# Will this change to a Trainium2 kernel pass its check?

The kernel runs 3 model parts in a row (olmo, olmoed, whisper) on the 8 cores of one Trainium2 chip. It is written with Tile and Bass and kept as a source tree under src/, which a build step joins into one file. The check builds it, runs it in the instruction-level simulator with the race detector on, and compares the outputs with a reference. The source before the change passes.

## The change

~~~diff
--- a/src/olmo/stages.py
+++ b/src/olmo/stages.py
@@ -131,7 +131,7 @@
     down_units(k, 1, (6, 7), copies(k, "ADAD"))
     return k.ex.let_go(*(t[0:1, 0:1] for t in k.part[0]))
 def first_rows(k, next_x):
-    k.fill.emit(4)
+    k.fill.emit(5)
     square_rows(k, fold_partials(k, 0, 1), 0)
     own_sums(k, 0, 0)
     own_rows(k, 0)
--- a/src/olmoed/down.py
+++ b/src/olmoed/down.py
@@ -36,14 +36,14 @@
         copy(out=k.y[:, HALF * n : HALF * (n + 1)], in_=ps_y[n][:])
 def last_expert_by_token(k):
     nc, s = k.nc, slice(CAP * (XC - 1), CAP * XC)
-    rows = k.tile("last_rows", [128, 4, 128], area="tail")
+    rows = k.tile("last_rows", [128, 4, 128], area="tail", at=0)
     blocks = [k.hid_all[:, TEAM - 1, 128 * i + s.start : 128 * (i + 1)] for i in range(4)]
     transposed(k, rows[s], k.turn([128, 4, 128], BF)[s], blocks, nc.vector.tensor_copy)
     yield
     ps = k.turn([128, 4, T])
     for i in range(4):
         nc.tensor.matmul(ps[:, i], lhsT=rows[s, i], rhs=k.put[s, TEAM - 1], start=True, stop=True)
-    out = k.tile("last_by_token", [128, 4, T], area="tail")
+    out = k.tile("last_by_token", [128, 4, T], area="tail", at=1)
     nc.scalar.copy(out=out[:], in_=ps[:])
     yield out
 def expert_rows(k, ps, r, x, i):
--- a/src/olmoed/experts.py
+++ b/src/olmoed/experts.py
@@ -21,7 +21,7 @@
 def token_rms(k):
     nc = k.nc
     k.tile("rstd2", [T, 1], F32, "slots")
-    sum_squares(k, k.rstd2[:], k.x2, k.tile("sq_junk2", [T, D], area="tail")[:])
+    sum_squares(k, k.rstd2[:], k.x2, k.tile("sq_junk2", [T, D], area="tail", at=0)[:])
     inv_rms(k, k.rstd2[:], k.rstd2[:], EPS, 1.0 / D)
     nc.scalar.preload_act_table_set("silu_and_others")
     nc.scalar.copy(out=k.tile("x2_cols", [T, DT], area="cols")[:], in_=k.x2[:, of_member(k, DT, TEAM)])
--- a/src/olmoed/loads.py
+++ b/src/olmoed/loads.py
@@ -30,9 +30,10 @@
         loads += block_loads(k, tiles, src, *GATE_UP_AT[name, c][e], 4)
         k.w |= {(name, e, 2 * c + h): getattr(k, t) for h, t in enumerate(tiles)}
     return loads
-def down_loads(k):
+def down_loads(k, xs):
     loads = []
-    for x, (area, at) in enumerate(DOWN_AT):
+    for x in xs:
+        area, at = DOWN_AT[x]
         src = by_partition(k.ins["w_down"][x])
         n = 4 if x < XT - 1 else 2
         for i in range(0, 4, n):
@@ -52,7 +53,8 @@
 def attention_loads(k):
     return [x for n in ("w_q", "w_k", "w_v") for x in head_loads(k, n)] + out_loads(k)
 def expert_loads(k):
-    return gate_up_loads(k, 0, "w_gate") + gate_up_loads(k, 0, "w_up") + gate_up_loads(k, 1, "w_gate", (0, 1))
+    loads = gate_up_loads(k, 0, "w_gate") + gate_up_loads(k, 0, "w_up") + gate_up_loads(k, 1, "w_gate", (0, 1))
+    return loads[:13], loads[13:]
 def late_expert_loads(k):
     return gate_up_loads(k, 1, "w_gate", (2, 3)) + gate_up_loads(k, 1, "w_up")
 
--- a/src/olmoed/plan.py
+++ b/src/olmoed/plan.py
@@ -13,10 +13,11 @@
     "xT": Span("turn", 0, 4),
     "junk": Span("turn", 12, 4),
     "rows": Span("turn", 20, 4),
-    "hidden": Span("turn", 0, 12, over=("xT",)),
-    "over_a": Span("turn", 12, over=("junk", "rows")),
+    "hidden": Span("turn", 0, 8, over=("xT",)),
+    "over_a": Span("mid", 0, 20, over=("mid", "early")),
     "over_c": Span("turn", 0, 12, over=("xT", "hidden")),
-    "tail": Span("turn", 12, over=("junk", "rows", "over_a")),
+    "tail": Span("turn", 8, 4, over=("over_c", "hidden")),
+    "turn": Span("turn", 12, over=("junk", "rows")),
     "x": Span("rest", 0, 4),
     "slots": Span("rest", 22.5, 3.5),
     "out": Span("rest", 26, 4),
@@ -30,7 +31,7 @@
     ("w_gate", 1): (("mid", 16), ("mid", 24), ("high", 0), ("high", 8)),
     ("w_up", 1): (("high", 16), ("high", 24), ("mid", 0), ("mid", 8)),
 }
-DOWN_AT = [("low", 4 * x) for x in range(16)]
+DOWN_AT = [("turn", 4 * x) for x in range(5)] + [("low", 4 * x) for x in range(11)]
 TURN = (0, 1, 2, 3, 4)
 BANK = {"warm": 5, "sums0": 6, "sums1": 7}
 def receive(k, before):
--- a/src/olmoed/stages.py
+++ b/src/olmoed/stages.py
@@ -3,7 +3,7 @@
 from src.olmoed.attention import (
     attend, norm_factors, raw_scores, rotation_tables, row_sum, send_row_sums, turn_heads, value_rows,
 )
-from src.olmoed.config import DC, F, T
+from src.olmoed.config import DC, F, T, XT
 from src.olmoed.constants import own_tokens, spread_expert_gain, spread_gates, spread_input_gain
 from src.olmoed.experts import exchange_hidden, gate_up_half, gather_tokens, hidden, token_rms
 from src.olmoed.loads import down_loads
@@ -36,13 +36,14 @@
     keep_warm(k, 8, "warm")
     attend(k)
 def partial_rows(k):
-    send_partial_rows(k)
+    return send_partial_rows(k)
+def routing(k):
     spread_gates(k)
     spread_expert_gain(k)
     assign_slots(k)
     slots_on_partitions(k)
     count_tokens(k)
-    keep_warm(k, 12, "warm")
+    keep_warm(k, 6, "warm")
 def finished_rows(k):
     send_residual_rows(k)
 def experts(k):
@@ -52,7 +53,7 @@
     k.ps_g, k.ps_u = k.turn([128, F]), k.turn([128, F])
     k.ps_last = [k.turn([128, F // 2]) for _ in range(2)]
     gate_up_half(k, 0)
-    k.stream(down_loads(k))
+    k.stream(down_loads(k, range(5, XT)))
     slot_scales(k)
     gate_up_half(k, 1, wait=WAIT_UP)
     hidden(k)
--- a/src/schedule.py
+++ b/src/schedule.py
@@ -14,32 +14,38 @@
 from src.whisper import plan as whisper_plan
 from src.whisper import stages as whisper_stages
 from src.whisper.config import T as TEXT
+from src.whisper.masks import masks_on_pool
 def run(olmo, olmoed, whisper):
     olmoed.tile("x", [P, D], area="x")
-    run_olmo(olmo, olmoed)
+    run_olmo(olmo, olmoed, whisper)
     run_olmoed(olmo, olmoed, whisper)
     run_whisper(olmo, olmoed, whisper)
-def run_olmo(olmo, olmoed):
+def run_olmo(olmo, olmoed, whisper):
     with olmo.ex.phase(olmo_plan.PHASE, [*olmo_plan.PHASE.tiles(olmo), olmoed.x]):
         olmo_stages.start(olmo)
         olmo_stages.queries_keys_values(olmo)
         olmo_stages.attention(olmo)
         olmo_stages.output_projection(olmo)
         olmoed_constants(olmoed)
-        olmoed.stream([olmoed_loads.small_load(olmoed), *olmoed_loads.attention_loads(olmoed)])
+        heads = olmoed_loads.attention_loads(olmoed)
+        olmoed.stream([olmoed_loads.small_load(olmoed), *heads[:4]])
         olmo_stages.hidden(olmo)
-        loads = olmoed_loads.expert_loads(olmoed)
-        olmoed.stream(loads[:3])
-        olmo_stages.first_sums(olmo)
+        sent = olmo_stages.first_sums(olmo)
+        olmoed.stream(heads[4:6], behind=sent)
         sent = olmo_stages.first_rows(olmo, olmoed.x)
-        olmoed.stream(loads[3:], behind=sent)
+        early, late = olmoed_loads.expert_loads(olmoed)
+        olmoed.stream(heads[6:] + early, behind=sent)
         olmoed_plan.receive(olmoed, olmo)
         olmoed_stages.prepare(olmoed)
         olmoed_stages.attention(olmoed)
-        olmoed_stages.partial_rows(olmoed)
+        sent = olmoed_stages.partial_rows(olmoed)
+        olmoed.stream(late, behind=sent)
+        olmoed_stages.routing(olmoed)
         olmoed.stream(olmoed_loads.late_expert_loads(olmoed))
         olmoed_stages.finished_rows(olmoed)
         olmo_stages.last_rows(olmo)
+        olmoed.stream(olmoed_loads.down_loads(olmoed, range(5)))
+        masks_on_pool(whisper)
         olmoed_stages.experts(olmoed)
 def run_olmoed(olmo, olmoed, whisper):
     overflow(olmoed)
@@ -55,11 +61,11 @@
         *_, first = add_halves(olmoed, olmoed.halves, whisper.x, range(3), slice(0, TEXT))
         whisper.stream(whisper_loads.input_loads(whisper), behind=first)
         sums_to_rank0(olmoed, olmoed.y, olmoed.halves, TEXT)
-    add_halves(olmoed, olmoed.halves, whisper.x, (3,), slice(0, TEXT))
-    add_halves(olmoed, olmoed.halves, whisper.x, range(4), slice(TEXT, P))
 def run_whisper(olmo, olmoed, whisper):
     with whisper.ex.phase(whisper_plan.PHASE, whisper_stages.receive_buffers(whisper)):
         whisper_stages.self_attention_half(whisper)
+        add_halves(olmoed, olmoed.halves, whisper.x, (3,), slice(0, TEXT))
+        add_halves(olmoed, olmoed.halves, whisper.x, range(4), slice(TEXT, P))
         whisper_stages.cross_attention_half(whisper)
         whisper_stages.last_norm(whisper)
         stores = [
--- a/src/whisper/stages.py
+++ b/src/whisper/stages.py
@@ -6,7 +6,7 @@
 from src.whisper.cross_kv import CrossKV
 from src.whisper.layernorm import ln_gathered, ln_input
 from src.whisper.loads import down_loads, query_loads, value_loads
-from src.whisper.masks import build_perm, copy_x_own, fills_on_pool, finish_masks, masks_on_pool
+from src.whisper.masks import build_perm, copy_x_own, fills_on_pool, finish_masks
 from src.whisper.mlp import mlp
 from src.whisper.plan import PHASE, PLAN
 from src.whisper.self_attn import project_qkv, self_attention, self_output
@@ -21,15 +21,14 @@
     return shared
 def prepare(k):
     k.maps("gates")
-    masks_on_pool(k)
     vector_tiles(k)
     k.side = Side(k, "const")
     build_perm(k)
     finish_masks(k)
 def start(k):
     k.fill = Fill()
+    k.gb_a = gain_bias_evac(k, "a", gain_bias_rows(k, "a", "k0"))[0]
     keep_warm(k, PLAN["warm0"], "S1")
-    k.gb_a = gain_bias_evac(k, "a", gain_bias_rows(k, "a", "k0"))[0]
 def self_attention_half(k):
     hT = ln_input(k)
     copy_x_own(k)
~~~

## Review

The change moves spans in the plan of olmoed. Which spans, offsets and tiles does src/olmoed/plan.py set before the change, and how does its receive function hand memory over?

~~~text
$ cat -n src/olmoed/plan.py | sed -n '1,80p'
1	from src.common.arena import Span
2	from src.common.exchange import Phase
3	from src.common.isa import CORES
4	from src.olmo.plan import flat
5	from src.olmoed.config import DT, F, T, TEAM
6	AREAS = {
7	    "low": Span("low"),
8	    "mid": Span("mid"),
9	    "attn": Span("high"),
10	    "high": Span("high", over=("attn",)),
11	    "const": Span("const", 5.75, 2.25),
12	    "early": Span("mid", 0, 16, over=("mid",)),
13	    "xT": Span("turn", 0, 4),
14	    "junk": Span("turn", 12, 4),
15	    "rows": Span("turn", 20, 4),
16	    "hidden": Span("turn", 0, 12, over=("xT",)),
17	    "over_a": Span("turn", 12, over=("junk", "rows")),
18	    "over_c": Span("turn", 0, 12, over=("xT", "hidden")),
19	    "tail": Span("turn", 12, over=("junk", "rows", "over_a")),
20	    "x": Span("rest", 0, 4),
21	    "slots": Span("rest", 22.5, 3.5),
22	    "out": Span("rest", 26, 4),
23	    "over_b": Span("rest", 26, 12.75, over=("out",)),
24	    "late": Span("rest", 26, 12.75, over=("out", "over_b")),
25	    "cols": Span("rest", 38.75, 1),
26	}
27	GATE_UP_AT = {
28	    ("w_gate", 0): [("low", 8 * e) for e in range(4)],
29	    ("w_up", 0): [("low", 32 + 8 * e) for e in range(4)],
30	    ("w_gate", 1): (("mid", 16), ("mid", 24), ("high", 0), ("high", 8)),
31	    ("w_up", 1): (("high", 16), ("high", 24), ("mid", 0), ("mid", 8)),
32	}
33	DOWN_AT = [("low", 4 * x) for x in range(16)]
34	TURN = (0, 1, 2, 3, 4)
35	BANK = {"warm": 5, "sums0": 6, "sums1": 7}
36	def receive(k, before):
37	    k.st_every = before.ssq_all[0 : 2 * CORES]
38	    k.parts, k.x2, k.x2_tile = flat(before.y_all1), flat(before.y_all0), before.y_all0
39	    k.hid_all = k.parts.rearrange("p (r f) -> p r f", r=TEAM)
40	OVERFLOW = Phase("over_c", {"over_every": ([128, CORES, F],)}, sets=("over",))
41	SUMS = Phase("hidden", {"halves": ([T, CORES, DT],)}, sets=("y", "y_rest"))
~~~

The plan sets "hidden" as turn 0 to 12, "tail" and "over_a" from turn 12, and all down weights in "low". How does src/common/arena.py turn a Span with over, and a tile with at, into bytes?

~~~text
$ cat -n src/common/arena.py | sed -n '1,54p'
1	from itertools import combinations, cycle
2	from typing import NamedTuple
3	from concourse import mybir
4	from src.common.isa import BF, F32, PSUM
5	KIB = 1024
6	ZONES = {"low": (0, 64), "mid": (64, 32), "high": (96, 32), "turn": (128, 32), "const": (160, 8), "rest": (168, 39.75)}
7	BANK_BYTES = 2048
8	class Span(NamedTuple):
9	    zone: str
10	    lo: float = 0
11	    size: float | None = None
12	    over: tuple = ()
13	    def range(self):
14	        start, whole = ZONES[self.zone]
15	        first = int((start + self.lo) * KIB)
16	        return first, first + int((whole - self.lo if self.size is None else self.size) * KIB)
17	def check_areas(layer, spans):
18	    for m, n in combinations(spans, 2):
19	        (a, b), (c, d) = spans[m].range(), spans[n].range()
20	        assert b <= c or d <= a or m in spans[n].over or n in spans[m].over, f"{layer}: areas {m} and {n} share bytes"
21	class Area:
22	    def __init__(self, pool, name, span):
23	        self.pool, self.name, self.places = pool, name, {}
24	        self.lo, self.hi = span.range()
25	        self.next = self.lo
26	    def tile(self, name, shape, dtype=BF, at=None):
27	        size = mybir.dt.size(dtype)
28	        for n in shape[1:]:
29	            size *= n
30	        size = -(-size // 32) * 32
31	        if at is not None:
32	            offset = self.lo + int(at * KIB)
33	        else:
34	            offset, room = self.places.setdefault(name, (self.next, size))
35	            assert size <= room, f"{name}: the first tile of this name was smaller"
36	            self.next = max(self.next, offset + room)
37	        assert self.lo <= offset and offset + size <= self.hi, f"{name}: area {self.name} is {offset + size - self.hi} bytes too small"
38	        return self.pool.tile(shape, dtype, name=name, tag=f"{name}_{offset}", offset=offset)
39	class Arena:
40	    def __init__(self, tc, stack):
41	        self.sbuf = stack.enter_context(tc.tile_pool(name="arena", bufs=1))
42	        self.psum = stack.enter_context(tc.tile_pool(name="banks", bufs=1, space=PSUM))
43	    def areas(self, layer, spans):
44	        check_areas(layer, spans)
45	        return {name: Area(self.sbuf, f"{layer}.{name}", span) for name, span in spans.items()}
46	    def bank(self, i, shape, dtype=F32, name="ps"):
47	        return self.psum.tile(shape, dtype, name=f"{name}_b{i}", tag=f"{name}_b{i}", offset=BANK_BYTES * i)
48	class Banks:
49	    def __init__(self, arena, names, turn):
50	        self.arena, self.names, self.turn = arena, names, cycle(turn)
51	    def tile(self, at, shape, dtype=F32, name="ps"):
52	        return self.arena.bank(self.names.get(at, at), shape, dtype, name)
53	    def next(self, shape, dtype=F32):
54	        return self.arena.bank(next(self.turn), shape, dtype)
~~~

Arena spans are asserted for overlap and size, and the pool places tiles at fixed offsets. What order does the schedule before the change give to the loads, the sums and the stages of the three layers?

~~~text
$ cat -n src/schedule.py | sed -n '1,72p'
1	from src.common.handover import add_halves, store, store_slots, sums_to_all, sums_to_rank0
2	from src.common.isa import P
3	from src.common.order import follow
4	from src.olmo import plan as olmo_plan
5	from src.olmo import stages as olmo_stages
6	from src.olmo.config import D
7	from src.olmoed import loads as olmoed_loads
8	from src.olmoed import plan as olmoed_plan
9	from src.olmoed import stages as olmoed_stages
10	from src.olmoed.constants import constants as olmoed_constants
11	from src.olmoed.down import down
12	from src.olmoed.overflow import overflow
13	from src.whisper import loads as whisper_loads
14	from src.whisper import plan as whisper_plan
15	from src.whisper import stages as whisper_stages
16	from src.whisper.config import T as TEXT
17	def run(olmo, olmoed, whisper):
18	    olmoed.tile("x", [P, D], area="x")
19	    run_olmo(olmo, olmoed)
20	    run_olmoed(olmo, olmoed, whisper)
21	    run_whisper(olmo, olmoed, whisper)
22	def run_olmo(olmo, olmoed):
23	    with olmo.ex.phase(olmo_plan.PHASE, [*olmo_plan.PHASE.tiles(olmo), olmoed.x]):
24	        olmo_stages.start(olmo)
25	        olmo_stages.queries_keys_values(olmo)
26	        olmo_stages.attention(olmo)
27	        olmo_stages.output_projection(olmo)
28	        olmoed_constants(olmoed)
29	        olmoed.stream([olmoed_loads.small_load(olmoed), *olmoed_loads.attention_loads(olmoed)])
30	        olmo_stages.hidden(olmo)
31	        loads = olmoed_loads.expert_loads(olmoed)
32	        olmoed.stream(loads[:3])
33	        olmo_stages.first_sums(olmo)
34	        sent = olmo_stages.first_rows(olmo, olmoed.x)
35	        olmoed.stream(loads[3:], behind=sent)
36	        olmoed_plan.receive(olmoed, olmo)
37	        olmoed_stages.prepare(olmoed)
38	        olmoed_stages.attention(olmoed)
39	        olmoed_stages.partial_rows(olmoed)
40	        olmoed.stream(olmoed_loads.late_expert_loads(olmoed))
41	        olmoed_stages.finished_rows(olmoed)
42	        olmo_stages.last_rows(olmo)
43	        olmoed_stages.experts(olmoed)
44	def run_olmoed(olmo, olmoed, whisper):
45	    overflow(olmoed)
46	    shared = olmoed_plan.SUMS.tiles(olmoed)
47	    olmoed.nc.gpsimd.memset(olmoed.halves[TEXT:, 1:], 0.0)
48	    with olmoed.ex.phase(olmoed_plan.SUMS, shared):
49	        whisper_stages.prepare(whisper)
50	        whisper.stream(whisper_loads.first_loads(whisper))
51	        down(olmoed)
52	        sums_to_all(olmoed, olmoed.y, olmoed.halves, TEXT)
53	        whisper_stages.start(whisper)
54	        whisper.tile("x", [P, D], area="x")
55	        *_, first = add_halves(olmoed, olmoed.halves, whisper.x, range(3), slice(0, TEXT))
56	        whisper.stream(whisper_loads.input_loads(whisper), behind=first)
57	        sums_to_rank0(olmoed, olmoed.y, olmoed.halves, TEXT)
58	    add_halves(olmoed, olmoed.halves, whisper.x, (3,), slice(0, TEXT))
59	    add_halves(olmoed, olmoed.halves, whisper.x, range(4), slice(TEXT, P))
60	def run_whisper(olmo, olmoed, whisper):
61	    with whisper.ex.phase(whisper_plan.PHASE, whisper_stages.receive_buffers(whisper)):
62	        whisper_stages.self_attention_half(whisper)
63	        whisper_stages.cross_attention_half(whisper)
64	        whisper_stages.last_norm(whisper)
65	        stores = [
66	            store(olmo, olmo.out[0:P, :], olmoed.x[:], whisper.nc.sync),
67	            store_slots(olmo, olmo.out[P:, :], olmo.out_all, whisper.nc.sync),
68	            store(olmoed, olmoed.out[:, :], whisper.x[:], whisper.nc.sync),
69	        ]
70	        follow(whisper.tc, stores[0].ins, whisper.gates["ln_m"], "stores behind an exchange")
71	        whisper_stages.last_product(whisper)
72	    store(whisper, whisper.out[:, :], whisper.recf[:].rearrange("t r c -> t (r c)"), whisper.nc.sync)
~~~

The schedule reads "halves" after the SUMS phase closes, and the change moves those reads into the whisper phase. What do add_halves, sums_to_all and sums_to_rank0 read, write and return?

~~~text
$ cat -n src/common/handover.py | sed -n '1,16p'
1	from src.common.isa import ALU, CORES
2	def rows_to_all(k, rows, x):
3	    k.ex.swap(x[:], rows, "x", repeat="R (t b) c -> S (R t) (b c)", sizes={"b": 8})
4	def sums_to_all(k, y, halves, rows):
5	    k.ex.swap(halves[0:rows], y[0:rows], "y", repeat="R p f -> S p R f")
6	def sums_to_rank0(k, y, halves, rows):
7	    k.nc.gpsimd.tensor_copy(halves[rows:, 0], y[rows:])
8	    k.ex.to_rank0(halves[rows:], "y_rest")
9	def add_halves(k, halves, x, ms, rows):
10	    die, w = CORES // 2, halves.shape[2]
11	    add = lambda m: k.nc.vector.tensor_tensor(out=x[rows, w * m : w * (m + 1)], in0=halves[rows, m], in1=halves[rows, die + m], op=ALU.add)
12	    return [add(m) for m in ms]
13	def store_slots(k, out, slots, queue=None):
14	    return store(k, out.rearrange("(r t) (b c) -> (t b) r c", r=CORES, b=8), slots, queue)
15	def store(k, out, rows, queue=None):
16	    return (queue or k.nc.scalar).dma_start(out=out, in_=rows)
~~~

add_halves reads "halves". Which zones do the whisper areas and receive buffers take, and do any lie on turn 0 to 32, low or mid?

~~~text
$ cat -n src/whisper/plan.py | sed -n '1,40p'
1	from src.common.arena import Span
2	from src.common.exchange import Phase
3	from src.common.isa import F32
4	from src.whisper.config import COLS, GH, HALF, PAD, T
5	AREAS = {
6	    "early": Span("mid", 0, 64),
7	    "later": Span("low"),
8	    "act": Span("turn", 12),
9	    "act_m": Span("turn", 0, 8),
10	    "x": Span("turn", 8, 4),
11	    "const": Span("rest", 4, 4),
12	    "act_c": Span("rest", 8, 14),
13	    "recv": Span("rest", 23.75),
14	}
15	EARLY = ("w_k", "w_v", "w_q", "w_ck", "w_cq", "w_o")
16	BANK = {"k0": 0, "k1": 1, "k2": 2, "t0": 3, "S0": 4, "S0a": 4, "S0b": 5, "S1": 6, "S1a": 6, "S1b": 7}
17	PHASE = Phase(
18	    "recv",
19	    {
20	        **{name: ([128, n * (8 * HALF + PAD)],) for name, n in (("recs_f", 3), ("recmA", 1), ("recmB", 2))},
21	        "rec1": ([T, 8, 86], F32),
22	        "mrec": ([T, GH], F32),
23	        "orec": ([128, GH, HALF],),
24	        "rec2": ([T, 8, 86], F32),
25	        "recd0": ([T, 8, COLS // 2],),
26	        "recd1": ([T, 8, COLS // 2],),
27	        "recf": ([T, 8, COLS],),
28	    },
29	    sets=("mix", "x1", "maxima", "outputs", "mixA", "mixB", "x2", "down0", "down1", "rows"),
30	)
31	PLAN = {
32	    "warm0": 26, "warm_a": 3, "qkvw": 4, "e3w": 14, "e4w": 17, "e5w": 2, "ln_m": 4,
33	    "e1": 14, "e2": 18, "ln_c": 3, "cq": 2, "per_pair": 2,
34	    "rescale_at": 5,
35	    "piece": 1280,
36	    "kv_order": "T00 T01 T10 T11 T20 T21 K00 T30 K01 T31 K02 K03 T40 K04 T41 K05 K06 T50 K07 T51 K08 K09 "
37	                "K10 K11 K12 K13 K14 K15 K16 K17 K18 K19 H0 H2 H4 H6 H8 "
38	                "V00 V01 V10 V11 V20 V21 V30 V31 V40 V41 V50 V51",
39	    "v_evac": "AAADDD",
40	}
~~~

Self attention now starts ahead of the last reads of "halves". Which steps do prepare, start and self_attention_half of whisper call, and in which order?

~~~text
$ cat -n src/whisper/stages.py | sed -n '1,57p'
1	from src.common.order import Fill
2	from src.common.place import Side
3	from src.common.products import keep_warm
4	from src.whisper.config import HALF, T
5	from src.whisper.cross_attn import cross_attention, cross_maxima, cross_output, cross_queries
6	from src.whisper.cross_kv import CrossKV
7	from src.whisper.layernorm import ln_gathered, ln_input
8	from src.whisper.loads import down_loads, query_loads, value_loads
9	from src.whisper.masks import build_perm, copy_x_own, fills_on_pool, finish_masks, masks_on_pool
10	from src.whisper.mlp import mlp
11	from src.whisper.plan import PHASE, PLAN
12	from src.whisper.self_attn import project_qkv, self_attention, self_output
13	from src.whisper.vectors import gain_bias_evac, gain_bias_rows, vector_tiles
14	def receive_buffers(k):
15	    shared = PHASE.tiles(k)
16	    for t, n in ((k.recs_f, 3), (k.recmA, 1), (k.recmB, 2)):
17	        k.nc.gpsimd.memset(t[:, 8 * n * HALF:], 0.0)
18	    k.recs = k.recs_f[:, 0:24 * HALF].rearrange("p (r c) -> p r c", r=8)
19	    k.recd = (k.recd0[:], k.recd1[:])
20	    k.nc.gpsimd.memset(k.recf[:, 1:], 0.0)
21	    return shared
22	def prepare(k):
23	    k.maps("gates")
24	    masks_on_pool(k)
25	    vector_tiles(k)
26	    k.side = Side(k, "const")
27	    build_perm(k)
28	    finish_masks(k)
29	def start(k):
30	    k.fill = Fill()
31	    keep_warm(k, PLAN["warm0"], "S1")
32	    k.gb_a = gain_bias_evac(k, "a", gain_bias_rows(k, "a", "k0"))[0]
33	def self_attention_half(k):
34	    hT = ln_input(k)
35	    copy_x_own(k)
36	    fills_on_pool(k)
37	    k.kv = CrossKV(k)
38	    keep_warm(k, PLAN["warm_a"], "S1")
39	    qkv = project_qkv(k, hT)
40	    keep_warm(k, PLAN["qkvw"], "S1", 256)
41	    self_attention(k, *qkv)
42	    k.stream(query_loads(k), behind=k.gates["mix"])
43	    k.fill.emit(PLAN["e1"])
44	    self_output(k)
45	    k.fill.emit(PLAN["e2"])
46	def cross_attention_half(k):
47	    hT = ln_gathered(k, k.rec1, k.gb_c, k.perm[:], "c")
48	    k.stream(value_loads(k), behind=k.gates["ln_c"])
49	    cross_queries(k, hT)
50	    diag = cross_maxima(k)
51	    k.stream(down_loads(k), behind=k.gates["maxima"])
52	    cross_attention(k, diag)
53	    cross_output(k)
54	def last_norm(k):
55	    k.hT_m = ln_gathered(k, k.rec2, k.gb_m, k.c.ident[0:T, 0:T], "m")
56	def last_product(k):
57	    mlp(k, k.hT_m)
~~~

Whisper "act_m" lies over the bytes of "halves", whose last adds now come later. Which lines in all of src/ allocate in "act_m", "act", "over", "own" and similar named areas, and where is k.x read?

~~~text
$ grep -rnE '"act_m"|area="(act|over|own|ys?|part|x|sums|rest)"|k\.x[^0-9a-zA-Z_]|norm_tiles|area=f' src
src/olmoed/outproj.py:12:    terms = [(t[:].rearrange("p a i -> p (a i)"), src) for t, src in ((k.own, k.x), (k.rowsel, k.parts))]
src/olmoed/qkv.py:9:        transposes(k, ps, [k.x[:, 1024 * (q // 2) + 4 * (q % 2) + j : 1024 * (q // 2 + 1) : 8] for j in range(4)])
src/olmoed/qkv.py:13:    sum_squares(k, k.rstd[:], k.x[:], k.tile("sq_junk", [T, D], area="junk")[:])
src/whisper/cross_attn.py:88:    oth, own = k.tile("oth", [128, GH, HALF], area="act"), k.tile("own", [128, GH, HALF], F32, "act")
src/whisper/cross_attn.py:121:    nc.vector.tensor_tensor(k.tile("x2", [T, COLS], F32, "act_m")[:], yps[0:T, 0:COLS], k.x1r[:], ALU.add)
src/whisper/masks.py:14:    g.memset(k.tile("QBs", [128, 3, 2, HALF], area="act")[:], 0.0)
src/whisper/masks.py:15:    k.tile("mix", [128, HALF, 3], area="act")
src/whisper/masks.py:16:    k.tile("mixA", [128, HALF], area="act")
src/whisper/masks.py:17:    g.memset(k.tile("mixB", [128, HALF, 2], area="act")[64:128, :, 1:2], 0.0)
src/whisper/masks.py:18:    g.memset(k.tile("QBf", [128, 6 * T + PAD], area="act")[:], 0.0)
src/whisper/masks.py:31:    k.nc.scalar.copy(k.tile("x_own", [T, COLS], area="act")[:], k.x[0:T, own(k, COLS)])
src/whisper/plan.py:9:    "act_m": Span("turn", 0, 8),
src/whisper/self_attn.py:18:    kT = k.tile("kT", [128, 3, T], area="act")
src/whisper/self_attn.py:19:    v = k.tile("v", [T, GH + 1, 64], area="act")
src/whisper/self_attn.py:32:    d = k.tile(name, [n, GH, n], area="act")
src/whisper/self_attn.py:57:    pT = k.tile("pT_s", [T, GH, HALF], area="act")
src/whisper/self_attn.py:82:    x1 = k.tile("x1", [T, COLS], F32, "act_m")
src/whisper/layernorm.py:14:    flat = k.tile("hT_" + tag, [128, KT * T + PAD], area="act_m" if tag == "m" else "act")
src/whisper/layernorm.py:34:    v, x = k.nc.vector, k.x[0:T, 0:D]
src/whisper/layernorm.py:40:    h = k.tile("h_a", [T, D], area="act")
src/whisper/layernorm.py:44:    pay = k.tile("pay_" + tag, [T, 86], F32, "act_m")
src/whisper/layernorm.py:50:    xb, rest = k.tile("xb_" + tag, [T, COLS], area="act_m"), k.tile("xr_" + tag, [T, COLS], F32, "act_m")
src/whisper/layernorm.py:60:    h = k.tile("h_" + tag, [T, D], area="act_m" if tag == "m" else "act")
src/schedule.py:18:    olmoed.tile("x", [P, D], area="x")
src/schedule.py:54:        whisper.tile("x", [P, D], area="x")
src/olmo/stages.py:28:    k.tile("qT", [P, H, T], area="over", at=8)
src/olmo/stages.py:29:    k.tile("kT", [P, H, T], area="over", at=9)
src/olmo/stages.py:92:    k.tile("x2T", [P, KT, T], area="over", at=0)
src/olmo/stages.py:127:    k.tile("late", [P, 4, CW], F32, area="over", at=24)
src/olmo/stages.py:128:    k.part = [[k.tile(f"part{i}_{n}", [P, 512], area="over", at=12 + 4 * i + n) for n in range(4)] for i in range(NT)]
src/olmo/attention.py:11:    qh = k.tile(f"qh{i}", [P, CW], area="over", at=3 + i)
src/olmo/attention.py:15:    kh = k.tile(f"kh{i}", [P, CW], area="over", at=3.5 + i)
src/olmo/attention.py:32:    k.pr[i] = k.tile(f"prob{i}", [P, H, (i + 1) * P], F32, area="over", at=i)
src/olmo/attention.py:33:    k.pn[i] = k.tile(f"probn{i}", [P, H, (i + 1) * P], area="over", at=5 + i / 2)
src/olmo/attention.py:43:    k.pts[i] = [k.tile(f"pts{i}{h}", [P, n, P], area="over", at=6.5 + i / 2 + h * n / 4) for h in range(H)]
src/olmo/attention.py:48:    mt = k.tile(f"mixT{i}", [P, H, P], area="over", at=10 + i / 2)
src/olmo/ffn.py:20:    k.hT = [k.tile(f"hT{m}", [P, T], area="over", at=8 + m / 2) for m in range(FT)]
src/olmo/loads.py:13:    k.x = [k.tile(f"x{i}", [P, D], area="x") for i in range(NT)]
src/olmo/loads.py:14:    x_loads = [Load((t, k.ins["x"][i * P : (i + 1) * P, :])) for i, t in enumerate(k.x)]
src/olmo/loads.py:19:            t = k.tile(f"{m}{h}", [P, 8, CW], area="over", at=8 * n + 4 * h)
(44 lines in all)
~~~

The grep gave layernorm.py lines 14, 44, 50 and 60 with "act_m". Does ln_input allocate pay_a in "act_m", and which columns and rows of x does it read?

~~~text
$ cat -n src/whisper/layernorm.py | sed -n '10,62p'
10	    inv_rms(k, rstd[:], mv[:, 1:2], EPS)
11	    return rstd
12	def transpose_h(k, h, gb, perm, tag):
13	    nc, (gain, bias) = k.nc, gb
14	    flat = k.tile("hT_" + tag, [128, KT * T + PAD], area="act_m" if tag == "m" else "act")
15	    nc.gpsimd.memset(flat[:, KT * T:], 0.0)
16	    hT = flat[:, 0:KT * T].rearrange("p (k t) -> p k t", k=KT)
17	    views = []
18	    for (_, ks), at in zip(EVAC, ("S0a", "S1a", "S0b", "S1b")):
19	        ps = k.bank(at, [128, len(ks), T], BF, f"tr_{tag}{at}")
20	        views.append(ps)
21	        transposes(k, ps, [h[:, i::KT] for i in ks], perm)
22	    if tag == "c":
23	        k.fill.emit(PLAN["ln_c"])
24	    if tag == "m":
25	        keep_warm(k, PLAN["ln_m"], "t0")
26	    for (eng, ks), ps in zip(EVAC, views):
27	        for n, i in enumerate(ks):
28	            if eng == "D":
29	                nc.vector.tensor_scalar(hT[:, i, :], ps[:, n, :], gain[:, i:i + 1], bias[:, i:i + 1], ALU.mult, ALU.add)
30	            else:
31	                nc.scalar.activation(hT[:, i, :], ps[:, n, :], AF.Identity, bias=bias[:, i:i + 1], scale=gain[:, i:i + 1])
32	    return flat, hT
33	def ln_input(k):
34	    v, x = k.nc.vector, k.x[0:T, 0:D]
35	    st, mv = k.tile("st_a", [T, 4, 6], F32, "const"), k.tile("mv_a", [T, 2], F32, "const")
36	    for i in range(4):
37	        v.bn_stats(st[:, i, :], x[:, 320 * i:320 * (i + 1)])
38	    v.bn_aggr(mv[:], st[:])
39	    rstd = rstd_of(k, mv, "a")
40	    h = k.tile("h_a", [T, D], area="act")
41	    v.tensor_scalar(h[:], x, mv[:, 0:1], rstd[:], ALU.subtract, ALU.mult)
42	    return transpose_h(k, h, k.gb_a, k.perm[:], "a")
43	def residual_payload(k, ps, tag):
44	    pay = k.tile("pay_" + tag, [T, 86], F32, "act_m")
45	    pb = pay[:].bitcast(BF)[:, 0:COLS]
46	    k.nc.vector.tensor_copy(pb, ps)
47	    k.nc.vector.bn_stats(pay[:, 80:86], pb)
48	    return pay
49	def split_residual(k, x, tag):
50	    xb, rest = k.tile("xb_" + tag, [T, COLS], area="act_m"), k.tile("xr_" + tag, [T, COLS], F32, "act_m")
51	    k.nc.gpsimd.tensor_copy(xb[:], x[:])
52	    k.nc.gpsimd.tensor_tensor(rest[:], x[:], xb[:], ALU.subtract)
53	    return xb, rest
54	def ln_gathered(k, rec, gb, perm, tag):
55	    v = k.nc.vector
56	    mv = k.tile("mv_" + tag, [T, 2], F32, "const")
57	    k.gates["ln_" + tag] = v.bn_aggr(mv[:], rec[:, :, 80:86])
58	    rstd = rstd_of(k, mv, tag)
59	    x = rec[:].bitcast(BF)[:, :, 0:COLS]
60	    h = k.tile("h_" + tag, [T, D], area="act_m" if tag == "m" else "act")
61	    v.tensor_scalar(h[:].rearrange("t (r c) -> t r c", r=8), x, mv[:, 0:1], rstd[:], ALU.subtract, ALU.mult)
62	    return transpose_h(k, h, gb, perm, tag)
~~~

ln_input allocates nothing in "act_m" and residual_payload does. Does self_output, inside self_attention_half, write its "act_m" tiles ahead of the moved adds, and on which engines?

~~~text
$ cat -n src/whisper/self_attn.py | sed -n '62,84p'
62	            lo, n = 64 * (h % 2), (1 if h < 4 else 2)
63	            nc.tensor.matmul(dst[lo:lo + 64 * n, h // 2, :], src(h, n), pT[:, h, :], start=True, stop=True)
64	    rl = k.tile("rl_s", [128, 3, HALF], F32, "act")
65	    per_head(L, lambda h, n: ones[0:T, 0:64 * n])
66	    inverse = inverse_ln(k, rl[:], L[:])
67	    next(inverse)
68	    per_head(O, lambda h, n: v[:, h:h + n, :].rearrange("t h d -> t (h d)"))
69	    next(inverse)
70	    k.gates["mix"] = nc.vector.tensor_tensor(k.mix[:].rearrange("p t b -> p b t"), O[:], rl[:], ALU.mult)
71	    k.ex.swap(k.recs, k.mix[:].rearrange("p t b -> p (t b)"), "mix", repeat=GATHER)
72	def self_output(k):
73	    nc = k.nc
74	    yps = k.bank("t0", name="y1_ps")
75	    y, at = yps[:, 0:COLS], [(g, b) for g in range(4) for b in range(3)]
76	    open_with_bias(k, y, "b_o")
77	    nc.tensor.matmul(y, k.c.ident[0:T, :], k.x_own[:], start=False, stop=False)
78	    mixT = lambda i: k.recs_f[:, 288 * at[i][0] + at[i][1]:288 * at[i][0] + at[i][1] + 3 * 127 + 1:3]
79	    contract(k, y, mixT, lambda i: k.w_o[:, *at[i], :], range(len(at)), first=False)
80	    pay = residual_payload(k, yps[0:T, 0:COLS], "1")
81	    k.ex.swap(k.rec1[:], pay[:], "x1", repeat=GATHER)
82	    x1 = k.tile("x1", [T, COLS], F32, "act_m")
83	    nc.scalar.copy(x1[:], yps[0:T, 0:COLS])
84	    k.x1b, k.x1r = split_residual(k, x1, "1")
~~~

self_output puts pay_1 and x1 in "act_m" ahead of the adds. Which passages in docs say how pool.tile with offset treats a tile still to be read?

~~~text
$ grep -rnE 'pool\.tile\(.*offset|offset=N|Deadlock detected|earlier tile|overwritten tile|stale tile|no longer (live|valid)' docs
(library or docs, not printed)
~~~

The grep pointed to lines 48 to 62 and 206 of docs/trainium-docs/programming-models/02-tile.md. What do lines 44 to 67 say of a read of an older tile after a later overlapping tile was written?

~~~text
$ cat -n docs/trainium-docs/programming-models/02-tile.md | sed -n '44,67p'
(library or docs, not printed)
~~~

Line 48 of the Tile page answers it: tiles placed with offset= may overlap, and the first write of one is held until every tile previously written on the same bytes has had its last use. Worked through: "halves" is turn 0 to 8; pay_1, the first whisper "act_m" tile, also starts at turn 0; the moved adds stand behind its copy on the vector engine. Does the check of the changed kernel report this cycle?

## Verdict

1. The change moves the last two add_halves from before the whisper phase to after self_attention_half, and moves spans, loads and masks.
2. Before, all reads of halves (area "hidden", turn 0 to 8 after the change) preceded whisper's "act_m" tiles (turn 0 to 8, src/whisper/plan.py line 9).
3. Now self_output (src/whisper/self_attn.py lines 80 to 84) allocates pay_1 and x1 in "act_m" first. residual_payload writes pay_1 with nc.vector.tensor_copy (layernorm.py line 46). The moved adds on nc.vector read halves (handover.py line 11) later.
4. Tile makes the first write of pay_1 wait for the last use of halves. That use stands behind it on the same engine, and cross_attention_half follows in turn. Nothing breaks this circle. This risk weighs most: the build likely finds the cycle.
5. ln_input reads columns 0 to D in 4 blocks of 320, so 1280; the columns of block 3 start at 960.
6. Down weights at turn 12 upward: "over_a" has moved to mid and "tail" to turn 8 to 12, so the spans are disjoint; the loads come after last_rows.

Forecast: deadlock.

## The check

~~~text
tile_stack_olmo_olmoed_whisper.py: 49 modules, 2277 lines
E   concourse.bass_interp.DeadlockException: Deadlock detected!
E   Tile pay_1_3683 (needed by I-3684, InstTensorCopy from src/whisper/layernorm.py:46) is waiting for a slot of tag 'pay_1_131072' of pool 'arena' (bufs=1); live tiles on the bytes of that tag's free slots: halves_2974.
E   Tile vbT_b3_3725 (needed by I-3726, InstMatmult from src/whisper/vectors.py:37) is waiting for a slot of tag 'vbT_b3' (without tag= or offset=, a tile's tag is its name) of pool 'banks' (bufs=1); live tiles on the bytes of that tag's free slots: y1_ps_b3_3668.
E   If tiles on the same bytes must be live at the same time, give one of them other bytes, for example with offset= or a larger ring window.
Core 0 deadlocked waiting for tile slot pay_1_3683 (space=SB, bytes=45056, tag=Some("pay_1_131072_arena_95")) in I-3684
Core 0 deadlocked waiting for tile slot vbT_b3_3725 (space=PSUM, bytes=262144, tag=Some("vbT_b3_banks_98")) in I-3726
(cores stuck: [0]; every core's waits and its program are in check.log)
1 failed
~~~

## Finding the cause

The build confirmed the cycle: pay_1 from src/whisper/layernorm.py line 46 waits for the bytes of halves at offset 131072. The second message, vbT_b3 behind y1_ps, names a PSUM bank that y1_ps holds in self_output. With the adds placed after self_attention and ahead of self_output, does the check still stop, and if so on which tile?

The build stops because pay_1, written at src/whisper/layernorm.py line 46, waits for a slot on bytes where halves is live. The offset 131072 is 128 * 1024, the start of turn. self_output (src/whisper/self_attn.py line 80) makes pay_1 in "act_m", turn 0 to 8, where "hidden" holds halves. The change moved the last two add_halves calls in src/schedule.py behind self_attention_half, which contains self_output. halves therefore keeps its bytes until adds on the vector engine that stand behind the copy into pay_1 on that same engine. vbT_b3 waits for bank 3, which y1_ps holds; y1_ps is read by that stuck copy, so this is likely a consequence. Splitting the half ahead of self_output puts the adds into the time of the mix exchange.

~~~diff
--- a/src/schedule.py
+++ b/src/schedule.py
@@ -66,6 +66,7 @@
         whisper_stages.self_attention_half(whisper)
         add_halves(olmoed, olmoed.halves, whisper.x, (3,), slice(0, TEXT))
         add_halves(olmoed, olmoed.halves, whisper.x, range(4), slice(TEXT, P))
+        whisper_stages.self_output_half(whisper)
         whisper_stages.cross_attention_half(whisper)
         whisper_stages.last_norm(whisper)
         stores = [
--- a/src/whisper/stages.py
+++ b/src/whisper/stages.py
@@ -39,6 +39,7 @@
     keep_warm(k, PLAN["qkvw"], "S1", 256)
     self_attention(k, *qkv)
     k.stream(query_loads(k), behind=k.gates["mix"])
+def self_output_half(k):
     k.fill.emit(PLAN["e1"])
     self_output(k)
     k.fill.emit(PLAN["e2"])
~~~

The build likely gets past pay_1 and vbT_b3, since the last reads of halves then precede the first write in "act_m". The check likely passes; what remains uncertain is the masks on the shared bytes at rest 4 and the reordered streams, which no run has reached so far.

~~~text
tile_stack_olmo_olmoed_whisper.py: 49 modules, 2279 lines
Relative error of output 0 in the simulator: 4.606e-03
Relative error of output 1 in the simulator: 5.827e-03
Relative error of output 2 in the simulator: 6.940e-03
1 passed
~~~

The fix was run again with one part left out at a time (lines of the changed kernel):
- src/schedule.py:69: needed; without it: E   AttributeError: 'common_program__Layer' object has no attribute 'x1b'
- src/whisper/stages.py:42: needed; without it: 

## Why

The changed src/schedule.py places the last two add_halves calls, which read halves on the vector engine, after self_attention_half. That function contains self_output, where residual_payload (src/whisper/layernorm.py line 46) copies into pay_1, also on the vector engine. pay_1 lies in "act_m" and halves in "hidden"; both areas start at turn 0. The build stopped with pay_1 waiting for a slot while halves was live on its bytes. The message also named vbT_b3 waiting on y1_ps; the runs do not isolate that wait. With self_output and the two fill.emit calls around it split off behind the adds, the check passed. In these runs, the order with the last reads of halves before the first write of pay_1 held, and the order with the last two add_halves calls behind it failed at the build.

Read before the verdict: src/olmoed/plan.py:1-80, src/common/arena.py:1-54, src/schedule.py:1-72, src/common/handover.py:1-16, src/whisper/plan.py:1-40, src/whisper/stages.py:1-57, src/whisper/layernorm.py:10-62, src/whisper/self_attn.py:62-84, docs/trainium-docs/programming-models/02-tile.md:44-67.
